# Will this change to a Trainium2 kernel pass its check?

The kernel runs 3 model parts in a row (aimv2, helium, llama1b) on the 8 cores of one Trainium2 chip. It is written with Tile and Bass and kept as a source tree under src/, which a build step joins into one file. The check builds it, runs it in the instruction-level simulator with the race detector on, and compares the outputs with a reference. The source before the change passes.

## The change

~~~diff
--- a/src/aimv2/stages.py
+++ b/src/aimv2/stages.py
@@ -2,7 +2,7 @@
 from src.aimv2 import config, front, loads
 from src.aimv2 import mlp as hidden
 from src.aimv2 import output as projection
-from src.common import norms, pe
+from src.common import exchange, norms, pe
 from src.helium import angles, fold
 from src.helium import loads as h_loads
 from src.llama1b import cache
@@ -22,6 +22,7 @@
         front.run(nc, A, L, W, R)
     K.X.move(K.A["a_mixS"][:, :, :], K.A["a_mixT"][:, :], rearrange="R e (S t) -> S e R t", sizes=dict(R=8, S=8, t=64))
 def output(K):
+    exchange.probe(K.X, K.A["dbg"][:, :], K.A["ones"][:, :])
     with K.section("helium_twice") as (nc, A, L, W, R):
         angles.twice(nc, A, L, W)
     K.warm(8)
--- a/src/common/consts.py
+++ b/src/common/consts.py
@@ -8,7 +8,7 @@
     AT[_n] = (_at, _at + _w)
     _at += _w
 TOTAL = _at
-TENSORS = [("consts", (128, TOTAL), BF), ("ones", (128, 128), BF), ("eps", (128, 2), F32)]
+TENSORS = [("consts", (128, TOTAL), BF), ("ones", (128, 128), BF), ("eps", (128, 2), F32), ("dbg", (8, 128), BF)]
 def table():
     c = np.zeros((128, TOTAL), np.float32)
     r = np.arange(128)
--- a/src/common/exchange.py
+++ b/src/common/exchange.py
@@ -23,6 +23,16 @@
                                        dma_engine_mask=to.peer_dma_mask)
             if rank == 0:
                 self.handle.wait_inc(sem, total, acquire=[out])
+def probe(X, dst, src):
+    slots = [X.slot() for _ in range(8)]
+    for arm in X.tc.SwitchCoreId([E.Pool], n=NODE):
+        rank = arm.logical % 8
+        to = peer(arm.logical, rank)
+        X.handle.remote_dma(dst[rank:rank + 1, :], src[0:1, :], remote_sem=slots[rank], pid=to.peer_pid, routing_id=to.peer_routing_id,
+                            dma_engine_mask=to.peer_dma_mask)
+        if rank == 0:
+            for r in range(8):
+                X.handle.wait_inc(slots[r], bin(peer(r, r).peer_dma_mask).count("1"), acquire=[dst], block_collective=True)
 def peer(core, distance):
     return get_cc_xor_peer_info(core, distance)
 @contextmanager
--- a/src/common/kit.py
+++ b/src/common/kit.py
@@ -16,7 +16,7 @@
     def exchanges(self):
         ordered = {E.PE, E.Activation, E.DVE, E.Pool}
         self.nc.gpsimd.memset(self.A["l_rp"][:, :], 0.0)
-        with self.tc.manual_schedule(engines=ordered), exchange.opened(self.tc, [self.A[n][:] for n in RECEIVED], 24) as self.X:
+        with self.tc.manual_schedule(engines=ordered), exchange.opened(self.tc, [self.A[n][:] for n in RECEIVED] + [self.A['dbg'][:]], 40) as self.X:
             yield
     def warm(self, count):
         with self.section("warm") as (nc, A, L, W, R):
~~~

## Review

The change adds a probe exchange in src/common/exchange.py that uses eight semaphore slots and a new tensor dbg. The first question is how the existing exchange code takes slots, sends and waits.

~~~text
$ cat -n src/common/exchange.py | sed -n '1,70p'
1	from contextlib import contextmanager
2	from concourse.mybir import EngineType as E
3	from concourse.replica_groups import get_cc_xor_peer_info
4	GROUPS = [list(range(8))]
5	NODE = 128
6	class Exchange:
7	    def __init__(self, tc, handle):
8	        self.tc, self.handle, self.used = tc, handle, 0
9	    def slot(self):
10	        self.used += 1
11	        return self.handle.sems[self.used - 1]
12	    def move(self, out, src, **pattern):
13	        sem = self.slot()
14	        inc = self.handle.remote_dma_broadcast_einops(out, src, remote_sem=sem, **pattern)
15	        self.handle.wait_inc(sem, inc, acquire=[out])
16	    def to_first(self, out, pairs):
17	        sem, total = self.slot(), sum(bin(peer(r, r).peer_dma_mask).count("1") * len(pairs(r)) for r in range(8))
18	        for arm in self.tc.SwitchCoreId([E.Pool], n=NODE):
19	            rank = arm.logical % 8
20	            to = peer(arm.logical, rank)
21	            for dst, src in pairs(rank):
22	                self.handle.remote_dma(dst, src, remote_sem=sem, pid=to.peer_pid, routing_id=to.peer_routing_id,
23	                                       dma_engine_mask=to.peer_dma_mask)
24	            if rank == 0:
25	                self.handle.wait_inc(sem, total, acquire=[out])
26	def peer(core, distance):
27	    return get_cc_xor_peer_info(core, distance)
28	@contextmanager
29	def opened(tc, outs, count):
30	    with tc.collective(replica_groups=GROUPS, shared_outs=outs, sems=count) as handle:
31	        yield Exchange(tc, handle)
~~~

The lines show that a slot is a fresh index into handle.sems, and to_first waits once on rank 0 for a summed count with no block_collective. The next question is where block_collective, wait_inc and remote_dma are defined in the library.

~~~text
$ grep -rnE 'block_collective|def wait_inc|def remote_dma|def collective\b|shared_outs' lib/concourse
(library or docs, not printed)
~~~

The search pointed to lib/concourse/tile.py: the collective's contract up to line 682, and wait_inc from line 727. The question here is what a blocking wait executes and which later work it holds.

~~~text
$ cat -n lib/concourse/tile.py | sed -n '665,744p'
(library or docs, not printed)
~~~

By tile.py, a wait_inc on one of the collective's slots executes nothing itself unless block_collective is set, and a token keeps the transfers and waits of one collective in traced order on Pool's queue. The next question is what the rest of wait_inc says about what a blocking wait holds back.

~~~text
$ cat -n lib/concourse/tile.py | sed -n '744,823p'
(library or docs, not printed)
~~~

The wait_inc lines confirm that a wait with block_collective set executes on Pool, and that what the same collective traces behind it (transfers, signals, further waits) is not issued until the count is reached. The question here is which lines of src name the exchange object, its sends, its waits, the slot count and dbg or ones.

~~~text
$ grep -rnE 'X\.move|X\.to_first|exchange|RECEIVED|"ones"|dbg|wait_inc|remote_dma|SwitchCoreId|\.slot\(' src
src/aimv2/stages.py:23:    K.X.move(K.A["a_mixS"][:, :, :], K.A["a_mixT"][:, :], rearrange="R e (S t) -> S e R t", sizes=dict(R=8, S=8, t=64))
src/aimv2/stages.py:43:        K.X.move(K.A[f"a_hmT{h}"][:, :, :, :], K.A[f"a_hm{h}"][:, :, :], repeat="R p k t -> S p R k t")
src/aimv2/stages.py:51:    K.X.move(K.A[f"a_rp{h}{p}"][:, :, :, :], K.A[f"a_yp{h}{p}"][:, :, :, :].rearrange("p s k t -> p (s k t)"),
src/aimv2/stages.py:86:    K.X.move(K.A["a_uT0"][:, :, :, :], K.A["a_u0"][:, :, :], repeat="R p k t -> S p R k t")
src/aimv2/stages.py:96:    K.X.move(K.A["a_uT1"][:, :, :, :], K.A["a_u1"][:, :, :], repeat="R p k t -> S p R k t")
src/aimv2/stages.py:102:        K.X.move(K.A["h_x20"][:, 0, :], K.A["a_rows0"][16:32, :, :].rearrange("t c n -> t (c n)"), rearrange="R t (S n) -> S (R t) n",
src/aimv2/stages.py:105:        K.X.move(K.A["h_x21"][:, :, :], K.A["a_rows1"][:, :, :].rearrange("t c n -> t (c n)"),
src/aimv2/stages.py:109:    K.X.to_first(y0[:, 2 * h:2 * h + 2, :], lambda r: [(y0[16 * r:16 * r + 16, 2 * h + i, :], rows[16 * i:16 * i + 16, 0, :]) for i in range(2)])
src/aimv2/output.py:40:    c = L.pe.up(pe.group(nc, s, ((A["ones"][:, :], sq[:, k, :]) for k in range(8))))
src/schedule.py:10:    with K.exchanges():
src/common/kit.py:3:from src.common import arena, consts, exchange, lanes, pe, ring, stream
src/common/kit.py:4:RECEIVED = ("a_mixS", "a_hmT0", "a_hmT1", "a_rp00", "a_rp01", "a_rp10", "a_rp11", "a_uT0", "a_uT1", "a_y0A", "h_x20", "h_x21", "h_scoutA", "h_x3A",
src/common/kit.py:16:    def exchanges(self):
src/common/kit.py:19:        with self.tc.manual_schedule(engines=ordered), exchange.opened(self.tc, [self.A[n][:] for n in RECEIVED], 24) as self.X:
src/common/consts.py:11:TENSORS = [("consts", (128, TOTAL), BF), ("ones", (128, 128), BF), ("eps", (128, 2), F32)]
src/common/exchange.py:13:        sem = self.slot()
src/common/exchange.py:14:        inc = self.handle.remote_dma_broadcast_einops(out, src, remote_sem=sem, **pattern)
src/common/exchange.py:15:        self.handle.wait_inc(sem, inc, acquire=[out])
src/common/exchange.py:17:        sem, total = self.slot(), sum(bin(peer(r, r).peer_dma_mask).count("1") * len(pairs(r)) for r in range(8))
src/common/exchange.py:18:        for arm in self.tc.SwitchCoreId([E.Pool], n=NODE):
src/common/exchange.py:22:                self.handle.remote_dma(dst, src, remote_sem=sem, pid=to.peer_pid, routing_id=to.peer_routing_id,
src/common/exchange.py:25:                self.handle.wait_inc(sem, total, acquire=[out])
src/common/pe.py:12:    ones = A["ones"]
src/common/norms.py:9:    L.pool.up(nc.gpsimd.memset(A["ones"][:, :], 1.0))
src/common/norms.py:10:    L.pool.last(A["eps"], A["ones"])
src/llama1b/stages.py:46:    K.X.to_first(K.A["l_rp"][:, :], lambda r: [(K.A["l_rp"][16 * r:16 * r + 16, :], K.A["l_yp"][:, :])])
src/helium/stages.py:24:        K.X.move(K.A["h_scoutA"][:, :, :, :], K.A["h_scout"][:, :, :], repeat="R p h t -> S p R h t")
src/helium/stages.py:28:    K.X.move(K.A[f"h_mixA{i}"][:, :, :, :], K.A[f"h_mix{i}"][:, :, :], repeat="R p h t -> S p R h t")
src/helium/stages.py:34:    K.X.move(K.A["h_x3A"][:, :, :, :], K.A["h_x3"][:, :, :], repeat="R p n t -> S p R n t")
src/helium/stages.py:39:    K.X.to_first(y1[:, :, :], lambda r: [(y1[:, r, :], K.A[f"h_y1{i}"][:, :])])
~~~

The change puts the probe at the head of aimv2.output. The next question is where output stands in the schedule.

~~~text
$ cat -n src/schedule.py | sed -n '1,80p'
1	from src.aimv2 import config as a_config
2	from src.aimv2 import stages as aimv2
3	from src.common import consts, kit
4	from src.helium import config as h_config
5	from src.helium import stages as helium
6	from src.llama1b import config as l_config
7	from src.llama1b import stages as llama
8	def run(tc, ins, outs):
9	    K = kit.Kit(tc, ins, (consts.TENSORS, a_config.TENSORS, h_config.TENSORS, l_config.TENSORS))
10	    with K.exchanges():
11	        aimv2.attention(K)
12	        llama.constants(K)
13	        aimv2.output(K)
14	        aimv2.first_up(K)
15	        aimv2.down(K, 0, 0)
16	        aimv2.down(K, 0, 1)
17	        aimv2.second_up(K)
18	        aimv2.down(K, 1, 0)
19	        aimv2.down(K, 1, 1)
20	        helium.project(K, 0)
21	        helium.turn(K, 0)
22	        aimv2.close(K)
23	        helium.weights(K, 0)
24	        llama.keys(K, range(0, 4))
25	        aimv2.rows(K, 0)
26	        helium.mix(K, 0)
27	        llama.merge(K)
28	        llama.keys(K, range(4, 8))
29	        aimv2.rows(K, 1)
30	        helium.scout(K)
31	        helium.send(K, 0)
32	        helium.project(K, 1)
33	        llama.gain(K)
34	        helium.turn(K, 1)
35	        aimv2.result(K, 0)
36	        aimv2.result(K, 1)
37	        llama.project(K)
38	        helium.weights(K, 1)
39	        helium.weights(K, 2)
40	        llama.weights(K)
41	        helium.mix(K, 1)
42	        llama.values(K)
43	        llama.mix(K)
44	        helium.mix(K, 2)
45	        llama.output(K)
46	        for i in range(3):
47	            helium.output(K, i)
48	        llama.total(K)
49	        results(K, outs)
50	def results(K, outs):
51	    nc, A = K.nc, K.A
52	    with K.tc.If(K.pid == 0):
53	        nc.sync.dma_start(out=outs[0][:, :].rearrange("(i p) n -> p i n", p=128), in_=A["a_y0A"][:, :, :])
54	        for i in range(3):
55	            nc.sync.dma_start(out=outs[1][i * 128:(i + 1) * 128, :], in_=A[f"h_y1A{i}"][:, :, :].rearrange("p r n -> p (r n)"))
56	        nc.sync.dma_start(out=outs[2][:, :], in_=A["l_y2"][:, :])
~~~

The grep lines show eight calls of X.move or X.to_first in src/aimv2/stages.py. The question here is what surrounds output in that file, and which Pool work stands ahead of and behind the probe.

~~~text
$ cat -n src/aimv2/stages.py | sed -n '1,80p'
1	from src.aimv2 import close as closing
2	from src.aimv2 import config, front, loads
3	from src.aimv2 import mlp as hidden
4	from src.aimv2 import output as projection
5	from src.common import norms, pe
6	from src.helium import angles, fold
7	from src.helium import loads as h_loads
8	from src.llama1b import cache
9	from src.llama1b import loads as l_loads
10	def attention(K):
11	    with K.section("aimv2_attention") as (nc, A, L, W, R):
12	        nc.scalar.preload_act_table_set(norms.TABLES)
13	        loads.first(nc, A, W, K.ins, K.table)
14	        norms.constants(nc, A, L)
15	        loads.output(nc, A, W, K.ins, (0, 1))
16	        K.pid = nc.sync.partition_id()
17	        loads.second(nc, A, W, K.ins, K.pid)
18	        loads.output(nc, A, W, K.ins, (2, 3))
19	        loads.third(nc, A, W, K.ins, K.table)
20	        h_loads.small(nc, A, W, K.ins)
21	        l_loads.small(nc, A, W, K.ins)
22	        front.run(nc, A, L, W, R)
23	    K.X.move(K.A["a_mixS"][:, :, :], K.A["a_mixT"][:, :], rearrange="R e (S t) -> S e R t", sizes=dict(R=8, S=8, t=64))
24	def output(K):
25	    with K.section("helium_twice") as (nc, A, L, W, R):
26	        angles.twice(nc, A, L, W)
27	    K.warm(8)
28	    with K.section("aimv2_output") as (nc, A, L, W, R):
29	        n = projection.residual(nc, A, L, W, R)
30	        for g in range(2):
31	            s = projection.project(nc, A, L, R, g, n)
32	            if g == 0:
33	                L.pe.hold(nc.sync, A.ready["a_mixS", 0][1])
34	                for name in ("q", "k"):
35	                    h_loads.raw(nc, A, W, K.ins, name)
36	        pe.warm(nc, A, L, 2)
37	        n = projection.factor(nc, A, L, R, A["a_sq"], A["a_rs"][:, :], s, 1024, config.EPS)
38	        for h in range(2):
39	            projection.spread(nc, A, L, h, n)
40	        nc.scalar.preload_act_table_set("silu_and_others")
41	        L.ends(A, pe="a_wo a_mixS a_sq ones consts", act="a_xrT a_x1 a_sq a_rs eps", dve="a_xrT a_x1 a_xg a_g a_rs")
42	    for h in range(2):
43	        K.X.move(K.A[f"a_hmT{h}"][:, :, :, :], K.A[f"a_hm{h}"][:, :, :], repeat="R p k t -> S p R k t")
44	    with K.section("helium_fold_q") as (nc, A, L, W, R):
45	        fold.gains(nc, A, L, W)
46	        fold.chunks(nc, A, L, W, "q", range(8))
47	        L.ends(A, dve="h_g2 h_g")
48	        angles.turn(nc, A, L, R)
49	        pe.warm(nc, A, L, 16)
50	def send(K, h, p):
51	    K.X.move(K.A[f"a_rp{h}{p}"][:, :, :, :], K.A[f"a_yp{h}{p}"][:, :, :, :].rearrange("p s k t -> p (s k t)"),
52	             rearrange="R p (S k t) -> S p R k t", sizes=dict(R=8, S=8, k=4, t=32))
53	def down(K, h, p):
54	    with K.section(f"aimv2_down{h}{p}") as (nc, A, L, W, R):
55	        hidden.down(nc, A, L, R, h, p, 0)
56	        if h == 0:
57	            fold.chunks(nc, A, L, W, "k", range(4 * p, 4 * p + 4))
58	        else:
59	            cache.pairs(nc, A, L, W, "K", p)
60	        L.ends(A, pe=f"a_wd a_hid{h}")
61	    send(K, h, p)
62	def first_up(K):
63	    with K.section("aimv2_up0") as (nc, A, L, W, R):
64	        for h, m in ((0, 0), (0, 1), (0, 2), (1, 0)):
65	            hidden.up(nc, A, L, R, h, m)
66	            if m == 1:
67	                L.pe.hold(nc.sync, L.pe.n)
68	                h_loads.raw(nc, A, W, K.ins, "v")
69	                h_loads.output(nc, A, W, K.ins)
70	        L.ends(A, pe="a_wg a_wu a_hmT0 a_hmT1", act="a_sil0 a_sil1", dve="a_sil1 a_hid1")
71	def second_up(K):
72	    with K.section("aimv2_up1") as (nc, A, L, W, R):
73	        for m in (1, 2):
74	            hidden.up(nc, A, L, R, 1, m)
75	            if m == 1:
76	                L.pe.hold(nc.sync, L.pe.n)
77	                l_loads.cache(nc, A, W, K.ins, "K")
78	            fold.chunks(nc, A, L, W, "v", range(4 * m - 4, 4 * m))
79	        nc.scalar.preload_act_table_set(norms.TABLES)
80	        for p in range(2):
~~~

The schedule shows the probe first in aimv2.output, behind aimv2.attention with its a_mixS move and llama.constants. The next question is where dbg lands in the plan of src/common/arena.py.

~~~text
$ cat -n src/common/arena.py | sed -n '1,50p'
1	from src.common import layout
2	from src.common.dtypes import BF, F32
3	BASE = 16512
4	def width(shape, dtype):
5	    n = 2 if dtype == BF else 4
6	    for s in shape[1:]:
7	        n *= s
8	    return (n + 31) // 32 * 32
9	class Arena:
10	    def __init__(self, nc):
11	        self.nc, self.end, self.t, self.ready = nc, BASE, {}, {}
12	        self.banks = [nc.alloc_psum_tensor(f"bank{i}", (128, 512), F32) for i in range(8)]
13	    def place(self, name, shape, dtype=BF):
14	        t = self.nc.alloc_sbuf_tensor_at(name, tuple(shape), dtype, offset=self.end)
15	        self.end += width(shape, dtype)
16	        self.t[name] = t
17	        return t
18	    def plan(self, *tables):
19	        todo = {name: (shape, dtype) for table in tables for name, shape, dtype in table}
20	        for generations in layout.REGIONS:
21	            start = top = self.end
22	            for names in generations:
23	                self.end = start
24	                for name in names:
25	                    self.place(name, *todo.pop(name))
26	                top = max(top, self.end)
27	            self.end = top
28	        for name, (shape, dtype) in todo.items():
29	            self.place(name, shape, dtype)
30	    def __getitem__(self, name):
31	        return self.t[name]
32	    def f32(self, b):
33	        return self.banks[b][:, :]
34	    def bf16(self, b):
35	        return self.banks[b][:, :].bitcast(BF)
~~~

In src, ones is written by memset on Pool at src/common/norms.py line 9. The question here is how that file writes and declares it.

~~~text
$ grep -rnE . src/common/norms.py
1:from concourse import mybir
2:ALU = mybir.AluOpType
3:ACT = mybir.ActivationFunctionType
4:TABLES = "natural_log_exp_and_others"
5:EPS = {1e-5: 0, 1e-6: 1}
6:def constants(nc, A, L):
7:    for value, c in EPS.items():
8:        L.pool.up(nc.gpsimd.memset(A["eps"][:, c:c + 1], value))
9:    L.pool.up(nc.gpsimd.memset(A["ones"][:, :], 1.0))
10:    L.pool.last(A["eps"], A["ones"])
11:    L.pool.hold(nc.scalar, L.pool.n)
12:    L.pool.hold(nc.tensor, L.pool.n)
13:def root(nc, A, L, sums, out, n, eps):
14:    rows = sums.shape[0]
15:    a = L.act.up(nc.scalar.activation(out=out, in_=sums, func=ACT.Ln, scale=1.0 / n, bias=A["eps"][0:rows, EPS[eps]:EPS[eps] + 1]))
16:    L.act.hold(nc.scalar, a)
17:    return L.act.up(nc.scalar.activation(out=out, in_=out, func=ACT.Exp, scale=-0.5))
18:def square_sum(nc, L, x, junk, out):
19:    return L.act.up(nc.scalar.activation(out=junk, in_=x, func=ACT.Square, accum_out=out))
20:def scale_rows(nc, L, out, x, factor):
21:    return L.dve.up(nc.vector.tensor_scalar(out=out, in0=x, scalar1=factor, scalar2=None, op0=ALU.mult))
~~~

Norms lines 9 and 10 write ones with Pool and declare it through L.pool.last. The question here is what up, last, hold, ends and section do in src/common/lanes.py.

~~~text
$ cat -n src/common/lanes.py | sed -n '1,80p'
1	from contextlib import contextmanager
2	class Lane:
3	    def __init__(self, home, name):
4	        self.home, self.sem, self.n, self.seen = home, home.tc.alloc_semaphore(name), 0, {}
5	    def up(self, ins, by=1):
6	        ins.then_inc(self.sem, by)
7	        self.n += by
8	        return self.n
9	    def hold(self, engine, n):
10	        if n > self.seen.get(engine.engine, 0):
11	            engine.wait_ge(self.sem, n)
12	            self.seen[engine.engine] = n
13	    def last(self, *tensors):
14	        self.home.done.setdefault((self.sem, self.n), []).extend(t[:] for t in tensors)
15	class Lanes:
16	    def __init__(self, tc, loads):
17	        self.tc, self.done = tc, None
18	        self.pe, self.act, self.dve, self.pool = (Lane(self, n) for n in ("pe", "act", "dve", "pool"))
19	        self.loads = [Lane(self, f"load{i}") for i in range(loads)]
20	    def ends(self, A, **names):
21	        for lane, text in names.items():
22	            getattr(self, lane).last(*(A[name] for name in text.split()))
23	    @contextmanager
24	    def section(self, name):
25	        lanes = [self.pe, self.act, self.dve, self.pool, *self.loads]
26	        for lane in lanes:
27	            lane.n, lane.seen = 0, {}
28	        self.done = {}
29	        with self.tc.tile_critical(name=name, done=self.done):
30	            yield
31	            for lane in lanes:
32	                if lane.n:
33	                    self.done.setdefault((lane.sem, lane.n), [])
34	        self.done = None
~~~

The lanes lines show that each section is a tile_critical with its own done table, in which norms.py line 10 enters ones under the Pool count; the arena places tensors outside layout.REGIONS after the regions, so dbg takes 256 bytes there unless a region names it. The question here is which names those regions hold.

~~~text
$ grep -rnE . src/common/layout.py
1:REGIONS = (
2:    (("a_x", "a_hs", "a_hT", "a_wq", "a_wk", "a_wv", "a_qT", "a_kT", "a_v", "a_p", "a_pT", "a_mixT"),
3:     ("a_yp00", "a_yp01", "a_yp10", "a_yp11", "a_sil0", "a_sil1", "a_hid0", "a_hid1", "l_K2", "l_V", "l_w")),
4:    (("a_wo",),
5:     ("l_KT", "l_wo")),
6:    (("h_wq", "h_wk", "h_wv"),
7:     ("h_qb", "h_t2", "h_qr", "h_p0", "h_p1", "h_p2", "l_wk", "l_pT", "l_dg", "l_vx", "l_M", "l_kn", "l_a", "l_b")),
8:    (("l_K",),
9:     ("h_pT0", "h_pT1", "h_pT2", "l_p", "a_rows0")),
10:    (("a_wg", "a_wu", "a_wd"),
11:     ("l_V2", "l_yp", "l_qk", "l_v", "a_rows1"),
12:     ("l_y2",)),
13:)
~~~

Open: write-block sharing of dbg, whether 40 slots fit, the SBUF limit, and the engine split. The question is whether the changed kernel passes when none of the lines read shows a failing order or count.

## Verdict

1. The change adds dbg, raises the slots from 24 to 40, and puts a probe at the head of aimv2.output. Each rank sends one row of ones to rank 0, whose Pool executes eight waits.
2. Counts: exchange.py line 11 hands out a fresh slot each time. Each probe slot has one sender, and its wait uses that peer's mask popcount, as to_first does at line 17. No different increment can meet it in the lines read.
3. Deadlock weighs most. tile.py lines 771 to 773 name two fatal cases: a later send in the awaited set, or a peer needing a later send of the waiter. Rank 0's own send precedes its waits, and the eight sends are traced before any send that rank 0 holds. The earlier a_mixS wait does not execute on Pool (exchange.py line 15, tile.py line 746). This closes the hazard.
4. Source: ones is set at norms.py line 9 and declared at line 10. The grep over src showed no later line that writes it by that name.
5. Destination: the rows are disjoint, and the diff adds no reader of dbg. Arena.plan gives dbg its own 256 bytes after eps. Sharing a write block with eps stays open; likely safe, since arena.py rounds widths to 32.
6. Also open: whether 40 slots fit, the SBUF end, and one row over several engines. Each likely holds, so the kernel likely passes.

Forecast: passes.

## The check

~~~text
tile_stack_aimv2_helium_llama1b.py: 43 modules, 1389 lines
Relative error of output 0 in the simulator: 3.955e-03
Relative error of output 1 in the simulator: 6.541e-03
Relative error of output 2 in the simulator: 7.869e-03
1 passed
~~~

## What the pass rests on

The changed kernel passed, with output errors of 3.955e-03, 6.541e-03 and 7.869e-03, so the open points on slot cap, SBUF end, engine split and write block did not fail. The next question is whether the separate slot per sender carries the safety of the eight executing waits, when one slot replaces the eight.

Each probe slot has one sender, so each of the eight executing waits on rank 0 can be met by the increments of one rank. With one slot shared by all eight senders, the waits in the loop ask for growing totals on a single semaphore, while the ranks raise it in no fixed order. An early wait can then be met by another rank's increments than the one it stands for. The final total still arrives, so no deadlock is expected; the race detector should name a semaphore race.

~~~diff
--- a/src/common/exchange.py
+++ b/src/common/exchange.py
@@ -24,7 +24,7 @@
             if rank == 0:
                 self.handle.wait_inc(sem, total, acquire=[out])
 def probe(X, dst, src):
-    slots = [X.slot() for _ in range(8)]
+    slots = [X.slot()] * 8
     for arm in X.tc.SwitchCoreId([E.Pool], n=NODE):
         rank = arm.logical % 8
         to = peer(arm.logical, rank)
~~~

The build should succeed and the run on 8 cores should stop with a SemaphoreRace from the race detector on the shared probe slot, likely at one of the waits of rank 0 in src/common/exchange.py.

~~~text
tile_stack_aimv2_helium_llama1b.py: 43 modules, 1389 lines
E   concourse.bass_interp.WorkerRaceCondition: Worker process crashed during simulation: 1 (exit code 1)
E   Worker 1 raised bass_rust.SemaphoreRace: core 3 (I-705) increments semaphore 118:collective_1_88 from 16 to 32 and is ordered neither after Pool (I-699)'s wait for it >= 16 nor after core 0 (I-694) (incremented it to 16), which that wait counted: on hardware it may land first and be what that wait saw instead.
1 failed
~~~

## Why

In src/common/exchange.py, probe takes eight slots; rank r raises slots[r] on rank 0, whose Pool executes one wait on each, for that sender's popcount. Each wait can thus be met by one rank's increments alone, and this version passed. With one slot in place of the eight, the run stopped with SemaphoreRace: core 3's increment of semaphore 118 from 16 to 32 was ordered neither after Pool's wait for at least 16 nor after core 0's increment, which that wait had counted. The runs do not isolate whether it matters that these waits execute. In these runs a slot raised by eight ranks held under a single wait for the whole count without block_collective, as in to_first, and failed under successive executing waits for growing counts; one slot per sender held.

Read before the verdict: src/common/exchange.py:1-70, lib/concourse/tile.py:665-744, lib/concourse/tile.py:744-823, src/schedule.py:1-80, src/aimv2/stages.py:1-80, src/common/arena.py:1-50, src/common/lanes.py:1-80.
